# Will this change to a Trainium2 kernel pass its check?

The kernel runs 3 model parts in a row (internlm, longf, tinymoe) on the 8 cores of one Trainium2 chip. It is written with Tile and Bass and kept as a source tree under src/, which a build step joins into one file. The check builds it, runs it in the instruction-level simulator with the race detector on, and compares the outputs with a reference. The source before the change passes.

## The change

~~~diff
--- a/src/common/program.py
+++ b/src/common/program.py
@@ -13,7 +13,7 @@
         self.flips = Banks(self.arena, [0, 1])
         self.spread = Banks(self.arena, [2, 3, 4, 5])
         self.pairs = Banks(self.arena, [2, 3])
-        self.wide = Banks(self.arena, [2, 3, 4, 5], width=2)
+        self.wide = Banks(self.arena, [4, 5, 0, 1], width=2)
         self.turns = Banks(self.arena, [5, 4])
         self.mixes = Banks(self.arena, [5])
         self.heads = Banks(self.arena, [7, 6])
--- a/src/common/softmax.py
+++ b/src/common/softmax.py
@@ -3,7 +3,10 @@
     for n, score in enumerate(scores):
         low, bias, total = (small[:, m, n : n + 1] for m in range(3))
         nc.vector.reduce_max(low, score, axis=FREE, negate=True)
-        nc.vector.tensor_single_scalar(bias, low, scale, ALU.mult)
+        if scale == 1.0:
+            bias = low
+        else:
+            nc.vector.tensor_single_scalar(bias, low, scale, ALU.mult)
         nc.scalar.activation(weights[n], score, FN.Exp, bias=bias, scale=scale, accum_out=total)
 def normalize(nc, weights, small):
     for n, tile in enumerate(weights):
--- a/src/longf/attention.py
+++ b/src/longf/attention.py
@@ -3,7 +3,7 @@
 from src.common.pe import chain, flip
 from src.common.softmax import softmax
 from src.common.types import BF16, CORES, F32, P
-from src.longf.config import HEAD, HEADS, NEAR, NEAR_TILES, SCALE, TILES
+from src.longf.config import HEAD, HEADS, NEAR, NEAR_TILES, TILES
 @dataclass(frozen=True)
 class Group:
     queries: slice
@@ -23,18 +23,17 @@
     out = k.scores.take("score2", [group.count, width], F32)
     mine = slice(h * HEAD, (h + 1) * HEAD)
     keys = plan.qkT[mine, 1, group.keys[0] * P : (group.keys[-1] + 1) * P]
-    k.nc.tensor.matmul(out[:], lhsT=plan.qkT[mine, 0, group.queries], rhs=keys, start=True, stop=False)
-    adds = masks(k, plan, group)
-    for last, (at, mask) in enumerate(adds, 1):
-        pair = (k.consts.ident[: group.count, : group.count], mask[:])
-        chain(k.nc, out[:, at : at + mask.shape[-1]], [pair], start=False, stop=last == len(adds))
+    for n, (at, mask) in enumerate(masks(k, plan, group)):
+        lhsT = k.consts.ident[: group.count, : group.count]
+        k.nc.tensor.matmul(out[:, at : at + mask.shape[-1]], lhsT=lhsT, rhs=mask[:], start=n == 0, stop=False, skip_group_check=True)
+    k.nc.tensor.matmul(out[:], lhsT=plan.qkT[mine, 0, group.queries], rhs=keys, start=False, stop=True, skip_group_check=True)
     return out
 def score_heads(k, plan, group):
     plan.scored[group] = [score(k, plan, group, h)[:] for h in range(HEADS)]
 def soften(k, plan, group):
     tiles = plan.weighted[group] = [plan.weights.take() for _ in range(HEADS)]
     flat = [t[: group.count].rearrange("t j r -> t (j r)")[:, : len(group.keys) * P] for t in tiles]
-    softmax(k.nc, flat, plan.scored[group], SCALE, plan.small.take()[: group.count])
+    softmax(k.nc, flat, plan.scored[group], 1.0, plan.small.take()[: group.count])
 def weigh(k, plan, group):
     score_heads(k, plan, group)
     soften(k, plan, group)
@@ -50,9 +49,8 @@
 def mix_values(k, plan, group, out):
     sums = k.sums.take("mix2", [P, group.count], F32)
     for h in range(HEADS):
-        at = 2 * HEADS * HEAD + h * HEAD
         turned = plan.weighted[group][h]
-        pairs = [(plan.qkv[:, key, at : at + HEAD], turned[:, n, : group.count]) for n, key in enumerate(group.keys)]
+        pairs = [(plan.v[:, key, h * HEAD : (h + 1) * HEAD], turned[:, n, : group.count]) for n, key in enumerate(group.keys)]
         chain(k.nc, sums[h * HEAD : (h + 1) * HEAD, :], pairs)
     copy(k.nc, "act", out, sums[:] if group.count == NEAR else sums[:].rearrange("e (s t) -> e s t", s=CORES))
 def owned(plan, j):
--- a/src/longf/near.py
+++ b/src/longf/near.py
@@ -65,9 +65,10 @@
         wide_chain(k, plan.near_down, pairs, False, True, [h])
         copy(k.nc, engine, part[:, HALVES[h]], plan.near_down[h][:])
     rows.scatter(link, plan.near_parts[:], part[:])
-def sum_parts(k, link, plan):
-    out = half_tiles(k, "near_sum", NEAR_OWN)
-    wide_chain(k, out, [(plan.near_owners[:], plan.near_parts[:])], True, True)
-    norm_rows(k, plan, plan.near_rows[:], out)
+def sum_parts(k, plan):
+    plan.near_sums = half_tiles(k, "near_sum", NEAR_OWN)
+    wide_chain(k, plan.near_sums, [(plan.near_owners[:], plan.near_parts[:])], True, True)
+def norm_sums(k, link, plan):
+    norm_rows(k, plan, plan.near_rows[:], plan.near_sums)
     rows.gather(link, plan.near_out_rows[:], plan.near_rows[:])
 
--- a/src/longf/plan.py
+++ b/src/longf/plan.py
@@ -1,7 +1,7 @@
 from src.common.arena import D
 from src.common.memory import BIASES, EARLY, GATHERED, LATE, WEIGHTS2, WORK, WORK_END, X_OWN, Y_ALL
 from src.common.types import BF16, CORES, F32, P
-from src.longf.config import HALF, HEADS, HIDDEN_STEPS, NEAR, NEAR_OWN, NEAR_TILES, OWN, QKV, ROWS, STEPS, TILES, TOKENS, WIDTH
+from src.longf.config import HALF, HEAD, HEADS, HIDDEN_STEPS, NEAR, NEAR_OWN, NEAR_TILES, OWN, QKV, ROWS, STEPS, TILES, TOKENS, WIDTH
 class Plan:
     def __init__(self, k):
         a = k.arena
@@ -21,7 +21,7 @@
         self.weights = s.ring("weights2", [P, 3, P], BF16, 4, "attn2-crit2")
         self.weightsT = s.ring("weights2T", [P, 3, P], BF16, 4, "attn2-crit2")
         self.small = s.ring("small2", [P, 4, HEADS], F32, 4, "attn2-crit2")
-        self.qkv = s.take("qkv2", [P, TILES, QKV], BF16, "attn2-crit2")
+        self.v = s.take("v2", [P, TILES, HEADS * HEAD], BF16, "attn2-crit2")
         self.qkT = s.take("qk2T", [P, 2, TOKENS], BF16, "attn2-crit2")
         self.near_mask = s.take("near_mask", [NEAR, NEAR_TILES * P], BF16, "attn2-crit2")
         s = k.area(WORK, WORK_END - 1760)
@@ -48,7 +48,7 @@
         s = k.area(D + 1536, D + 3520)
         self.norms = s.take("norms", [P, 2, HALF], BF16, "attn2-ffn2")
         self.params = s.take("params", [P, 2 * STEPS + 1, 8], F32, "attn2-ffn2")
-        s = k.area(WORK_END - 1760, WORK_END - 128)
+        s = k.area(WORK_END - 1760, WORK_END - 160)
         self.scratch = s.ring("scratch2", [P, 24], F32, 2, "crit2-ffn2")
     def _own(self, k):
         s = k.area(X_OWN, Y_ALL)
--- a/src/longf/qkv.py
+++ b/src/longf/qkv.py
@@ -1,15 +1,23 @@
 from src.common.evac import copy
-from src.common.pe import chain, flip
-from src.common.types import BF16, F32, P
-from src.longf.config import HEAD, HEADS, QKV, ROW_QKV, ROWS, STEPS
+from src.common.pe import chain
+from src.common.types import F32, P
+from src.longf.config import HEAD, HEADS, ROW_QKV, ROWS, SCALE, STEPS
 WIDE = HEADS * HEAD
-def project(k, plan, j):
-    out = k.sums.take("qkv2", [P, QKV], F32)
-    bias = (k.consts.row(ROW_QKV, ROWS, P), plan.rows[:, 0:QKV])
-    chain(k.nc, out[:], [bias, *((plan.flipped[j][:, s, :], plan.w_qkv[:, s, :]) for s in range(STEPS))])
-    copy(k.nc, "act", plan.qkv[:, j, :], out[:])
-def flip_heads(k, plan, j):
-    bank = k.flips.take("flip", [P, 2, P], BF16)
-    flip(k.nc, bank, [plan.qkv[:, j, n * WIDE : (n + 1) * WIDE] for n in range(2)], k.consts.ident)
-    copy(k.nc, "dve", plan.qkT[:, :, j * P : (j + 1) * P], bank[:])
+QUERY, KEY, VALUE = range(3)
+def columns(which):
+    return slice(which * WIDE, (which + 1) * WIDE)
+def project(k, plan, j, *parts):
+    out, ones = k.sums.take("qkv2", [P, len(parts), P], F32), k.consts.row(ROW_QKV, ROWS, P)
+    for n, which in enumerate(parts):
+        bias, w = plan.rows[:, columns(which)], plan.w_qkv[:, :, columns(which)]
+        steps = [(plan.flipped[j][:, s, :], w[:, s, :]) for s in range(STEPS)]
+        pairs = [(ones, bias), *steps] if which == VALUE else [(bias, ones), *((w, xT) for xT, w in steps)]
+        chain(k.nc, out[:, n, :], pairs)
+    for n, which in enumerate(parts):
+        if which == VALUE:
+            copy(k.nc, "act", plan.v[:, j, :], out[:, n, :])
+        elif which == KEY:
+            copy(k.nc, "dve", plan.qkT[:, KEY, j * P : (j + 1) * P], out[:, n, :])
+        else:
+            k.nc.scalar.mul(plan.qkT[:, QUERY, j * P : (j + 1) * P], out[:, n, :], SCALE)
 
--- a/src/longf/tokens.py
+++ b/src/longf/tokens.py
@@ -6,7 +6,9 @@
     return before.y_near[FIRST_TILE + j][:]
 def flip_tokens(k, plan, before, j):
     plan.flipped[j] = plan.xT.take() if j < TILES - 1 else plan.last_xT
-    bank = k.flips.take("flip", [P, STEPS, P], BF16)
-    flip(k.nc, bank, cut(rows_of(before, j)), k.consts.ident)
-    copy(k.nc, "act" if j == TILES - 1 else "dve", plan.flipped[j][:], bank[:])
+    blocks, half = cut(rows_of(before, j)), STEPS // 2
+    for h, engine in enumerate(("dve", "act")):
+        bank, mine = k.flips.take("flip", [P, half, P], BF16), slice(h * half, (h + 1) * half)
+        flip(k.nc, bank, blocks[mine], k.consts.ident)
+        copy(k.nc, engine, plan.flipped[j][:, mine, :], bank[:])
 
--- a/src/schedule.py
+++ b/src/schedule.py
@@ -111,7 +111,8 @@
             lambda: near.lift(k, p),
             lambda: near.begin_lower(k, p),
             lambda: near.lower(k, self.link, p),
-            lambda: near.sum_parts(k, self.link, p),
+            lambda: near.sum_parts(k, p),
+            lambda: near.norm_sums(k, self.link, p),
         )
         near_attention = (
             lambda: attention2.score_heads(k, p, group),
@@ -140,8 +141,7 @@
             "flip_rows": lambda: params2.flip_rows(k, p),
             "spread_norm": lambda n: own.spread_norm(k, p, n),
             "flip2": lambda j: tokens2.flip_tokens(k, p, self.one, j),
-            "project2": lambda j: qkv2.project(k, p, j),
-            "flip_heads2": lambda j: qkv2.flip_heads(k, p, j),
+            "project2": lambda j, *parts: qkv2.project(k, p, j, *parts or (qkv2.KEY, qkv2.QUERY, qkv2.VALUE)),
             "links": lambda n: (own_links, last_links)[n](),
             "load_heads": lambda: self.load(loads2.head_loads(k, p, self.pool_core)),
             "load_biases": lambda: self.load(loads2.bias_loads(k, p, self.core)),
@@ -185,8 +185,9 @@
             "load_small": lambda: self.load(loads3.small_loads(k, p)),
             "load_lift": lambda x, *which: self.load(loads3.lift_loads(k, p, x, which or (0, 1))),
             "load_lower": lambda x: self.load(loads3.lower_loads(k, p, x)),
-            "widen_gain": lambda: k.nc.scalar.copy(p.gain[:], p.gain_raw[:]),
+            "merge_gains": lambda: tokens3.merge_gains(k, p, self.two),
             "flip3": lambda: tokens3.flip_tokens(k, p, self.two),
+            "keep3": lambda: tokens3.keep_tokens(k, p, self.two),
             "scales": lambda: tokens3.scales(k, p),
             "factors": lambda: tokens3.factors(k, p),
             "lift": lift,
--- a/src/score.py
+++ b/src/score.py
@@ -43,7 +43,6 @@
 near_consts = step("near_consts")
 flip2 = step("flip2")
 project2 = step("project2")
-flip_heads2 = step("flip_heads2")
 links = step("links")
 load_own = step("load_own")
 weigh2 = step("weigh2")
@@ -66,7 +65,8 @@
 load_small = step("load_small")
 flip_rows = step("flip_rows")
 scales = step("scales")
-widen_gain = step("widen_gain")
+merge_gains = step("merge_gains")
+keep3 = step("keep3")
 flip3 = step("flip3")
 factors = step("factors")
 lift = step("lift")
@@ -87,27 +87,26 @@
     square(4, 1), add_squares(4), mix(3), q(4, 0), near_part(3), q(4, 1), raise_heads(4), turn(4),
 )
 CROSSING = (
-    near_sum(1), q(0, 0), near_sum(2), q(0, 1), raise_query(), near_sum(3), wake(16), mark_sent(1), load_lift(1, 1, after=1),
-    load_lift(0, 1),
-    flip_heads(4), score(4), flip2(0), begin_weights(4), project2(0), flip2(1), flip_heads2(0), project2(1), wake(8), flip_heads2(1), flip2(2),
-    project2(2), mark(2), hold_sends(2), heads(1), flip_heads2(2), wake(6),
+    near_sum(1), wake(10), near_sum(2), wake(10), near_sum(3), wake(10), mark_sent(1), load_lift(1, 1, after=1), load_lift(0, 1),
+    flip2(0), project2(0), flip2(1), project2(1), wake(4), flip2(2), project2(2, 1, 2), mark(2), hold_sends(2), heads(1),
 )
 LONGF = (
     near_attend(0), near_attend(1), near(0), wake(16), near_attend(2), near_attend(3), heads(2), mark_sent(3),
     load_lift(0, 0, after=3), load_lower(0), load_small(),
-    end_weights(4), flip_weights(4), flip_rows(), mix(4), wake(16),
-    near(1), near_part(4, "act", "act"), far_out(1), near(2), near(3), near(4), far_copy(1), wake(8), near(5), near(6), heads(3),
-    near_sum(4), far_out(2), wake(8),
-    near(7), heads(4), mark_sent(4), load_lift(2, 1, after=4), load_lift(2, 0), far_copy(2), turn_query(), far_out(3), far_copy(3), flip2(3),
-    project2(3), flip_query(), weigh2(0), flip_heads2(3), score(0), widen_gain(),
+    flip_heads(4), score(4), q(0, 0), begin_weights(4), q(0, 1), raise_query(), flip_rows(),
+    near(1), far_out(1), near(2), near(3), far_copy(1), near(4), wake(8), near(5), near(6), heads(3),
+    end_weights(4), far_out(2), flip_weights(4), wake(8), mix(4),
+    near(7), near_part(4, "act", "act"), near(8), heads(4), mark_sent(4), load_lift(2, 1, after=4), load_lift(2, 0), far_copy(2),
+    merge_gains(), turn_query(), far_out(3), far_copy(3), project2(2, 0), weigh2(0), flip_query(), wake(8),
 )
 TINYMOE = (
-    flip3(), begin_weights(0), weigh2(1), flip_weights2(0), lift(0, 0), mix2(0), end_weights(0), lift(0, 1), flip_weights2(1), weigh2(2),
-    flip_weights(0), lift(0, 2), mix2(1), mix(0), heads(0), weigh2(3), lift(0, 3), flip_weights2(2), far_out(4), far_copy(4), mix2(2),
-    flip_weights2(3), mix2(3), load_own(), links(0), own(0), near_part(0), load_lower(1), load_lift(3),
-    load_lower(2), lift(1, 0), scales(), lift(1, 1), far_out(0), lift(1, 2), far_copy(0), factors(), gate(0), lift(1, 3), gate(1),
-    spread_norm(0), spread_norm(1), first_sum(), lower(0), lift(2, 0), lift(2, 1), own(1), lift(2, 2), lift(2, 3), own(2), mark_sent(6),
-    load_lift(4, after=6), load_lower(3), load_lower(4), gate(2), lower(1), expert(3), own_lift(0), own_lift(1), own_lift(2),
+    flip3(), flip_weights2(0), mix2(0), lift(0, 0), keep3(), weigh2(1), lift(0, 1), near_sum(4), score(0), lift(0, 2), begin_weights(0),
+    flip_weights2(1), mix2(1), lift(0, 3), end_weights(0), scales(), lift(1, 0), flip_weights(0), factors(), lift(1, 1), mix(0), heads(0),
+    gate(0), flip2(3), far_out(4), far_copy(4), project2(3), lift(1, 2), weigh2(2), lift(1, 3), weigh2(3), gate(1), flip_weights2(2),
+    flip_weights2(3), mix2(2), mix2(3), load_own(), links(0), own(0), near_part(0), load_lower(1), load_lift(3),
+    load_lower(2), far_out(0), far_copy(0), lift(2, 0), lift(2, 1),
+    spread_norm(0), spread_norm(1), first_sum(), lower(0), lift(2, 2), lift(2, 3), own(1), gate(2), lower(1), own(2), mark_sent(6),
+    load_lift(4, after=6), load_lower(3), load_lower(4), expert(3), own_lift(0), own_lift(1), own_lift(2),
     own_lower(0), own_lower(1), own_lower(2), own(3), own_lower(3), own_lower(4), own_lower(5), own(4), links(1), send_far(),
     store_near(1, 2, 3, 4), store_far(), expert(4), own(5), lower(4), finish(0), own(6), own(7), finish(1), finish(2),
 )
--- a/src/tinymoe/experts.py
+++ b/src/tinymoe/experts.py
@@ -1,11 +1,12 @@
 from src.common.pe import chain
 from src.common.types import ALU, F32, FN, P
 from src.tinymoe.config import BANK_COLUMNS, EXPERTS, HIDDEN_STEPS, SOURCE_WIDTH, STEPS, TOKENS, WIDTH
+from src.tinymoe.tokens import ORDER
 def lift_banks(k, count=2):
     return [k.lifts.take("lift", [P, HIDDEN_STEPS, TOKENS], F32) for _ in range(count)]
 def lift_matrix(k, plan, w, bank, steps):
     for f in steps:
-        last = chain(k.nc, bank[:, f, :], [(w[:, s, f * P : (f + 1) * P], plan.hT[:, s, :]) for s in range(STEPS)])
+        last = chain(k.nc, bank[:, f, :], [(w[:, s, f * P : (f + 1) * P], plan.hT[:, s, :]) for s in ORDER])
     return last
 def lift(k, plan, x, quarter, sums):
     which, half = divmod(quarter, 2)
--- a/src/tinymoe/plan.py
+++ b/src/tinymoe/plan.py
@@ -33,9 +33,9 @@
         self.yT = d.take("yT", [P, source, TOKENS], BF16, "moe-moe2")
         self.squares = d.take("squares", [P, source, TOKENS], BF16, "moe")
         self.hidden = k.area(D, D + 1536).ring("hidden3", [P, HIDDEN_STEPS, TOKENS], BF16, 2, "moe-moe2")
-        s = k.area(WORK_END - 128, WORK_END)
+        s = k.area(WORK_END - 160, WORK_END)
         self.gain_raw = s.take("gain3", [P, STEPS // 2, 2], BF16, "attn2-moe2")
-        self.gain = s.take("gain3_wide", [P, STEPS // 2, 2], F32, "attn2-moe2")
+        self.merged = s.take("merged", [P, 2, STEPS], F32, "attn2-moe2")
         self.gates = s.take("gates", [TOKENS, EXPERTS], BF16, "attn2-moe2")
         s = k.area(D + 28_672, D + 36_864)
         self.parts = s.take("parts3", [TOKENS, CORES, COLUMNS], BF16, "ffn2-out")
--- a/src/tinymoe/tokens.py
+++ b/src/tinymoe/tokens.py
@@ -1,20 +1,31 @@
-from src.common.evac import scaled
 from src.common.norms import scale_and_shift
 from src.common.pe import chain, flip
 from src.common.types import ALU, BF16, F32, FN, P
+from src.longf.config import NORMS, ROW_NORMS
 from src.longf.params import norm_of, pair_columns
 from src.tinymoe.config import EPS, EXPERTS, SOURCE_WIDTH, STEPS, TOKENS
 SOURCE_STEPS = SOURCE_WIDTH // P
+ORDER = [n + at for n in range(SOURCE_STEPS) for at in range(0, STEPS, SOURCE_STEPS)]
+def merge_gains(k, plan, before):
+    for which in range(2):
+        row = ROW_NORMS + NORMS.index(("g_m", "b_m")[which])
+        source = before.params[:, SOURCE_STEPS : 2 * SOURCE_STEPS, row]
+        for at in range(0, STEPS, SOURCE_STEPS):
+            gain = plan.gain_raw[:].rearrange("p s b -> p (s b)")[:, at : at + SOURCE_STEPS]
+            k.nc.vector.tensor_tensor(plan.merged[:, which, at : at + SOURCE_STEPS], source, gain, ALU.mult)
 def flip_tokens(k, plan, before):
-    for b, engine in enumerate(("act", "dve")):
-        bank, mine = k.flips.take("flip", [P, SOURCE_STEPS // 2, TOKENS], BF16), range(b, SOURCE_STEPS, 2)
-        flip(k.nc, bank, [before.near_out_rows[:, pair_columns(n)] for n in mine], k.consts.ident)
-        for n in mine:
-            gain, bias = norm_of(before, "m", n, pairs=True)
-            scale_and_shift(k.nc, engine, plan.yT[:, n, :], bank[:, n // 2, :], gain, bias)
-    for n in range(STEPS):
-        engine = "act" if n % 4 == 3 else "dve"
-        scaled(k.nc, engine, plan.hT[:, n, :], plan.yT[:, n % SOURCE_STEPS, :], plan.gain[:, n // 2, n % 2 : n % 2 + 1])
+    plan.banks = []
+    for b in range(2):
+        bank = k.flips.take("flip", [P, SOURCE_STEPS // 2, TOKENS], BF16)
+        flip(k.nc, bank, [before.near_out_rows[:, pair_columns(n)] for n in range(b, SOURCE_STEPS, 2)], k.consts.ident)
+        plan.banks.append(bank)
+    for n in ORDER:
+        gain, bias = (plan.merged[:, which, n : n + 1] for which in range(2))
+        scale_and_shift(k.nc, ("dve", "act")[n % 2], plan.hT[:, n, :], plan.banks[n % 2][:, n % SOURCE_STEPS // 2, :], gain, bias)
+def keep_tokens(k, plan, before):
+    for n in range(SOURCE_STEPS):
+        gain, bias = norm_of(before, "m", n, pairs=True)
+        scale_and_shift(k.nc, ("dve", "act")[n % 2], plan.yT[:, n, :], plan.banks[n % 2][:, n // 2, :], gain, bias)
 def scales(k, plan):
     nc = k.nc
     nc.scalar.activation(plan.squares[:], plan.yT[:], FN.Square)
~~~

## Review

The change moves Banks in src/common/program.py, PSUM accumulation order in src/longf/attention.py and the step order in src/score.py. How does src/schedule.py turn the steps of src/score.py into calls, and in which order are the plans made?

~~~text
$ cat -n src/schedule.py | sed -n '1,80p'
1	from contextlib import ExitStack
2	from src import score
3	from src.common.exchange import exchange
4	from src.common.pe import keep_warm
5	from src.common.program import Program
6	from src.common.types import ENGINE, F32, P
7	from src.internlm import attention as attention1
8	from src.internlm import loads as loads1
9	from src.internlm import output as output1
10	from src.internlm import qkv as qkv1
11	from src.internlm import tokens as tokens1
12	from src.internlm.config import TILES as TILES1
13	from src.internlm.plan import Plan as Plan1
14	from src.longf import attention as attention2
15	from src.longf import loads as loads2
16	from src.longf import near, own
17	from src.longf import params as params2
18	from src.longf import qkv as qkv2
19	from src.longf import tokens as tokens2
20	from src.longf.plan import Plan as Plan2
21	from src.tinymoe import experts as experts3
22	from src.tinymoe import loads as loads3
23	from src.tinymoe import output as output3
24	from src.tinymoe import tokens as tokens3
25	from src.tinymoe.pipeline import Pipeline
26	from src.tinymoe.plan import Plan as Plan3
27	LATER_SENDS = 9
28	class Schedule:
29	    def __init__(self, k):
30	        self.k = k
31	        self.one, self.two, self.three = Plan1(k), Plan2(k), Plan3(k)
32	        self.links = ExitStack()
33	        self.link = self.mark = None
34	        self.steps = self.internlm() | self.longf() | self.tinymoe()
35	    def connect(self, outs, sends, stream=None, spare=0):
36	        self.links.close()
37	        self.link = self.links.enter_context(exchange(self.k.tc, outs, sends, stream, spare))
38	    def play(self, steps):
39	        for step in steps:
40	            self.mark = step.after
41	            self.steps[step.name](*step.numbers)
42	    def load(self, loads):
43	        self.k.stream.load(loads, self.mark)
44	    def begin(self):
45	        self.load(loads1.first_loads(self.k, self.one))
46	        self.core, self.pool_core = self.k.nc.sync.partition_id(), self.k.nc.gpsimd.partition_id()
47	        one, two = self.one, self.two
48	        near = [t for i in range(1, TILES1) for t in (one.near_parts[i], one.y_near[i])]
49	        arrivals = (*near, *one.mix_all, two.near_mix_all, two.near_parts, two.near_out_rows)
50	        self.connect([t[:] for t in arrivals], len(arrivals), spare=LATER_SENDS)
51	    def internlm(self):
52	        k, p = self.k, self.one
53	        def kv(i, c):
54	            if c == 0:
55	                qkv1.open_bank(k, p, i)
56	            qkv1.project(k, p, i, c, (1, 2), c == 0, (i, c) == (0, 1))
57	        def q(i, c):
58	            if (i, c) == (0, 0):
59	                qkv1.open_bank(k, p, i)
60	            qkv1.project(k, p, i, c, (0,), (i, c) == (0, 0), c == 1)
61	        return {
62	            "load_w_o": lambda: self.load(loads1.output_loads(k, p, self.core)),
63	            "load_far": lambda: self.load(loads1.far_loads(k, p, self.pool_core)),
64	            "stats": lambda i: tokens1.statistics(k, p, i, self.pool_core),
65	            "square": lambda i, half: tokens1.square_half(k, p, i, half),
66	            "add_squares": lambda i: tokens1.add_squares(k, p, i, self.pool_core),
67	            "flip": lambda i: tokens1.flip_tokens(k, p, i),
68	            "spread_gain": lambda: tokens1.spread_gain(k, p),
69	            "scale": lambda i: tokens1.scale_tokens(k, p, i),
70	            "kv": kv,
71	            "q": q,
72	            "raise_heads": lambda i: qkv1.scale_heads(k, p, i),
73	            "raise_key": lambda: qkv1.scale_heads(k, p, 0, qkv1.KEY),
74	            "raise_query": lambda: qkv1.scale_heads(k, p, 0, qkv1.QUERY),
75	            "turn": lambda i: qkv1.turn_heads(k, p, i),
76	            "turn_key": lambda: qkv1.turn_heads(k, p, 0, qkv1.KEY),
77	            "turn_query": lambda: qkv1.turn_heads(k, p, 0, qkv1.QUERY),
78	            "flip_key": lambda: qkv1.flip_heads(k, p, 0, qkv1.KEY),
79	            "flip_query": lambda: qkv1.flip_heads(k, p, 0, qkv1.QUERY),
80	            "flip_heads": lambda i: qkv1.flip_heads(k, p, i),
~~~

Which step names and functions do lines 81 to 160 of src/schedule.py bind, so that the order of near_sum and project2 can be followed?

~~~text
$ cat -n src/schedule.py | sed -n '81,160p'
81	            "weigh": lambda i: attention1.weigh(k, p, i),
82	            "begin_weights": lambda i: attention1.begin_weights(k, p, i),
83	            "end_weights": lambda i: attention1.end_weights(k, p, i),
84	            "flip_weights": lambda i, *engines: attention1.flip_weights(k, p, i, engines or ("dve", "act")),
85	            "score": lambda i: attention1.score_heads(k, p, i),
86	            "mix": lambda i: attention1.mix_values(k, p, i),
87	            "near_part": lambda i, *engines: output1.near_part(k, self.link, p, i, engines or ("act", "dve")),
88	            "near_sum": lambda i: output1.near_sum(k, self.link, p, i),
89	            "heads": lambda i: output1.gather_heads(self.link, p, i),
90	            "far_out": lambda i: output1.project_far(k, p, i),
91	            "far_copy": lambda i: output1.copy_far(k, p, i),
92	            "first_sum": lambda: output1.sum_rows(k, p, 0),
93	            "send_far": lambda: output1.send_far(self.link, p),
94	            "store_near": lambda *tiles: output1.store_near(k, p, tiles),
95	            "store_far": lambda: output1.store_far(k, self.link, p),
96	        }
97	    def longf(self):
98	        k, p = self.k, self.two
99	        def own_links():
100	            self.connect([t[:] for t in (p.mix_all, p.midT_all, *p.parts, self.one.near_parts[0])], 5, "own")
101	        def last_links():
102	            arrivals = (p.midT_all[:], self.three.parts[:], self.three.y_all[:], self.one.far[:, :, :], self.one.first[:, :, :])
103	            self.connect(arrivals, 4, "last")
104	        group = attention2.near_group()
105	        tile = attention2.tile_group
106	        near_steps = (
107	            lambda: near.begin_projection(k, p, self.one),
108	            lambda: near.end_projection(k, p),
109	            lambda: near.norm_mid(k, p),
110	            lambda: near.flip_mid(k, p),
111	            lambda: near.lift(k, p),
112	            lambda: near.begin_lower(k, p),
113	            lambda: near.lower(k, self.link, p),
114	            lambda: near.sum_parts(k, self.link, p),
115	        )
116	        near_attention = (
117	            lambda: attention2.score_heads(k, p, group),
118	            lambda: attention2.soften(k, p, group),
119	            lambda: attention2.flip_weights(k, p, group),
120	            lambda: (attention2.mix_values(k, p, group, p.near_mix[:]), attention2.gather_near(self.link, p)),
121	        )
122	        own_steps = (
123	            lambda: attention2.scatter_own(self.link, p),
124	            lambda: own.project(k, p),
125	            lambda: own.gather_mid(k, self.link, p),
126	            lambda: own.scatter_parts(self.link, p, 0),
127	            lambda: own.scatter_parts(self.link, p, 1),
128	            lambda: own.add(k, p),
129	            lambda: own.finish(k, p),
130	            lambda: own.send(self.link, p),
131	        )
132	        return {
133	            "mark": lambda n: k.marks.pass_by(k.nc.tensor, n),
134	            "mark_sent": lambda n: k.marks.pass_by(k.nc.gpsimd, n),
135	            "hold_sends": lambda n: k.marks.hold_sends(n),
136	            "late_consts": lambda: k.consts.late(),
137	            "wake": lambda n: keep_warm(k.nc, k.flips.take("warm", [P, P], F32)[:], k.consts.ident[:], n),
138	            "warm": lambda n, bank=0: keep_warm(k.nc, k.arena.psum("warm", [P, 512], F32, bank)[:], p.w_o[:, 0, 0:512], 2 * n),
139	            "near_consts": lambda: near.constants(k, p),
140	            "flip_rows": lambda: params2.flip_rows(k, p),
141	            "spread_norm": lambda n: own.spread_norm(k, p, n),
142	            "flip2": lambda j: tokens2.flip_tokens(k, p, self.one, j),
143	            "project2": lambda j: qkv2.project(k, p, j),
144	            "flip_heads2": lambda j: qkv2.flip_heads(k, p, j),
145	            "links": lambda n: (own_links, last_links)[n](),
146	            "load_heads": lambda: self.load(loads2.head_loads(k, p, self.pool_core)),
147	            "load_biases": lambda: self.load(loads2.bias_loads(k, p, self.core)),
148	            "load_rows": lambda: self.load(loads2.row_loads(k, p)),
149	            "load_own": lambda: loads2.load_own_rows(k, p, self.one),
150	            "weigh2": lambda j: attention2.weigh(k, p, tile(j)),
151	            "flip_weights2": lambda j: attention2.flip_weights(k, p, tile(j)),
152	            "mix2": lambda j: attention2.mix_values(k, p, tile(j), attention2.owned(p, j)),
153	            "near_attend": lambda n: near_attention[n](),
154	            "near": lambda n: near_steps[n](),
155	            "own": lambda n: own_steps[n](),
156	            "own_lift": lambda f: own.lift(k, p, f),
157	            "own_lower": lambda s: own.lower(k, p, s),
158	        }
159	    def tinymoe(self):
160	        k, p = self.k, self.three
~~~

How are SBUF areas and PSUM banks assigned in src/common/arena.py?

~~~text
$ cat -n src/common/arena.py | sed -n '1,64p'
1	from math import prod
2	from src.common.types import BYTES
3	SLOT = 36_864
4	A, B, C, D = (n * SLOT for n in range(4))
5	SMALL = 4 * SLOT
6	END = 212_800
7	BANK = 2048
8	PHASES = ("load", "attn1", "proj1", "attn2", "crit2", "ffn2", "moe", "moe2", "out")
9	def size_of(shape, dtype):
10	    return -(-prod(shape[1:]) * BYTES[dtype] // 32) * 32
11	class Arena:
12	    def __init__(self, tc, stack):
13	        self.pool = stack.enter_context(tc.sbuf_pool(name="arena", bufs=1))
14	        self.banks = stack.enter_context(tc.psum_pool(name="banks", bufs=1))
15	        self.spots = []
16	        self.count = 0
17	    def fresh(self, name):
18	        self.count += 1
19	        return f"{name}_{self.count}"
20	    def claim(self, name, at, size, life):
21	        first, last = (PHASES.index(x) for x in (life.split("-") * 2)[:2])
22	        assert at % 32 == 0 and at + size <= END, (name, at, size)
23	        for other, lo, hi, since, until in self.spots:
24	            clash = at < hi and lo < at + size and first <= until and since <= last
25	            assert not clash, f"{name} and {other} share bytes"
26	        self.spots.append((name, at, at + size, first, last))
27	    def put(self, name, shape, dtype, at):
28	        label = self.fresh(name)
29	        return self.pool.tile(list(shape), dtype, name=label, tag=label, offset=at)
30	    def sbuf(self, name, shape, dtype, at, life):
31	        self.claim(name, at, size_of(shape, dtype), life)
32	        return self.put(name, shape, dtype, at)
33	    def psum(self, name, shape, dtype, bank):
34	        assert bank + -(-prod(shape[1:]) * BYTES[dtype] // BANK) <= 8, name
35	        label = self.fresh(name)
36	        return self.banks.tile(list(shape), dtype, name=label, tag=label, offset=bank * BANK)
37	class Area:
38	    def __init__(self, arena, start, end):
39	        self.arena, self.at, self.end = arena, start, end
40	    def _room(self, name, shape, dtype, count=1):
41	        at = self.at
42	        self.at += size_of(shape, dtype) * count
43	        assert self.at <= self.end, f"{name} ends at {self.at}, past {self.end}"
44	        return at
45	    def take(self, name, shape, dtype, life):
46	        return self.arena.sbuf(name, shape, dtype, self._room(name, shape, dtype), life)
47	    def ring(self, name, shape, dtype, count, life):
48	        return Ring(self.arena, name, shape, dtype, self._room(name, shape, dtype, count), count, life)
49	class Banks:
50	    def __init__(self, arena, banks, width=1):
51	        self.arena, self.places, self.turn = arena, banks[::width], 0
52	    def take(self, name, shape, dtype):
53	        bank = self.places[self.turn % len(self.places)]
54	        self.turn += 1
55	        return self.arena.psum(name, shape, dtype, bank)
56	class Ring:
57	    def __init__(self, arena, name, shape, dtype, at, count, life):
58	        self.arena, self.name, self.shape, self.dtype, self.at, self.count, self.turn = arena, name, list(shape), dtype, at, count, 0
59	        self.size = size_of(shape, dtype)
60	        arena.claim(name, at, self.size * count, life)
61	    def take(self):
62	        at = self.at + self.size * (self.turn % self.count)
63	        self.turn += 1
64	        return self.arena.put(self.name, self.shape, self.dtype, at)
~~~

Arena.psum places a tile at bank times 2048 with no liveness check, and Banks.take rotates by a turn counter. Which pools hold which banks, including lifts and sums?

~~~text
$ cat -n src/common/program.py | sed -n '1,29p'
1	from src.common.arena import END, SMALL, Area, Arena, Banks
2	from src.common.consts import Consts
3	from src.common.order import Marks
4	from src.common.stream import Stream
5	CONSTANTS_END = SMALL + 1376
6	class Program:
7	    def __init__(self, tc, ins, outs, stack):
8	        self.tc, self.nc, self.ins, self.outs = tc, tc.nc, ins, outs
9	        self.arena = Arena(tc, stack)
10	        self.consts = Consts(self.nc, Area(self.arena, SMALL, CONSTANTS_END))
11	        self.marks = Marks(tc)
12	        self.stream = Stream(tc, self.marks)
13	        self.flips = Banks(self.arena, [0, 1])
14	        self.spread = Banks(self.arena, [2, 3, 4, 5])
15	        self.pairs = Banks(self.arena, [2, 3])
16	        self.wide = Banks(self.arena, [2, 3, 4, 5], width=2)
17	        self.turns = Banks(self.arena, [5, 4])
18	        self.mixes = Banks(self.arena, [5])
19	        self.heads = Banks(self.arena, [7, 6])
20	        self.parts = Banks(self.arena, [4, 5])
21	        self.far = Banks(self.arena, [6, 7])
22	        self.near = Banks(self.arena, [2, 3])
23	        self.scores = Banks(self.arena, [4, 5, 0, 1, 0, 1, 0, 1, 0, 1])
24	        self.sums = Banks(self.arena, [6, 7])
25	        self.lifts = Banks(self.arena, [2, 3, 4, 5])
26	        self.lone = Banks(self.arena, [0])
27	        self.own = Banks(self.arena, [0, 4, 5])
28	    def area(self, start=CONSTANTS_END, end=END):
29	        return Area(self.arena, start, end)
~~~

src/longf/near.py takes a new step norm_sums by the change. What do the near steps write and take, line by line?

~~~text
$ cat -n src/longf/near.py | sed -n '1,72p'
1	from src.common import rows
2	from src.common.consts import MASKED, keep
3	from src.common.evac import copy
4	from src.common.norms import row_stats, scale_and_shift, standardize
5	from src.common.pe import chain, cut, flip
6	from src.common.types import ALU, BF16, F32, FN, P
7	from src.longf.config import EPS, HALF, HIDDEN_STEPS, NEAR, NEAR_OWN, ROW_DOWN, ROW_O, ROWS, STEPS, WIDTH, WINDOW, WORKERS
8	from src.longf.params import norm_of
9	from src.longf.tokens import rows_of
10	HALVES = (slice(0, HALF), slice(HALF, WIDTH))
11	def constants(k, plan):
12	    nc = k.nc
13	    for n, pick in enumerate(plan.picks):
14	        nc.gpsimd.memset(pick[:], 1.0)
15	        keep(nc, pick[:], -2, ALU.is_equal, n * P - 1, 1, 0.0)
16	    nc.gpsimd.memset(plan.near_mask[:], 0.0)
17	    keep(nc, plan.near_mask[:], 1, ALU.is_ge, WINDOW - 1, -2, MASKED)
18	    keep(nc, plan.near_mask[:], -1, ALU.is_ge, WINDOW + 1, 2, MASKED)
19	    k.consts.spread_owners(plan.near_owners[:])
20	def half_tiles(k, name, count=NEAR):
21	    return [k.near.take(name, [count, HALF], F32) for _ in range(2)]
22	def wide_chain(k, out, pairs, start, stop, halves=(0, 1)):
23	    for h in halves:
24	        chain(k.nc, out[h][:], [(lhsT, rhs[:, HALVES[h]]) for lhsT, rhs in pairs], start=start, stop=stop)
25	def begin_projection(k, plan, before):
26	    out = plan.near_out = half_tiles(k, "near_out")
27	    bias = (k.consts.row(ROW_O, ROWS, NEAR), plan.rows[:])
28	    wide_chain(k, out, [bias, *((pick[:], rows_of(before, n)) for n, pick in enumerate(plan.picks))], True, False)
29	def end_projection(k, plan):
30	    wide_chain(k, plan.near_out, [(plan.near_mix_all[:, r, :], plan.w_o[:, r, :]) for r in range(WORKERS)], False, True)
31	def norm_rows(k, plan, out, sums):
32	    count, halves = out.shape[0], [t[:] for t in sums]
33	    scratch = plan.scratch.take()[:count]
34	    row_stats(k.nc, scratch[:, 12:14], halves, scratch[:, 0:12])
35	    standardize(k.nc, [out[:, half] for half in HALVES], halves, scratch[:, 12:14], EPS, scratch[:, 14:17], k.consts.half[:count, :])
36	def norm_mid(k, plan):
37	    plan.near_mid = plan.near_wide.take()
38	    norm_rows(k, plan, plan.near_mid[:], plan.near_out)
39	def flip_mid(k, plan):
40	    for h, engine in enumerate(("act", "dve")):
41	        bank = k.flips.take("flip", [P, STEPS // 2, NEAR], BF16)
42	        flip(k.nc, bank, cut(plan.near_mid[:, HALVES[h]]), k.consts.ident)
43	        for n in range(STEPS // 2):
44	            s = h * STEPS // 2 + n
45	            gain, bias = norm_of(plan, "a", s)
46	            scale_and_shift(k.nc, engine, plan.near_midT[:, s, :], bank[:, n, :], gain, bias)
47	def lift(k, plan):
48	    bank = k.sums.take("near_hidden", [P, HIDDEN_STEPS, NEAR], F32)
49	    ones = k.consts.ident[0:HIDDEN_STEPS, 0:HIDDEN_STEPS].unsqueeze(2).to_broadcast([HIDDEN_STEPS, HIDDEN_STEPS, NEAR])
50	    k.nc.tensor.matmul(bank[:], lhsT=plan.b_up[:], rhs=ones, start=True, stop=False)
51	    for f in range(HIDDEN_STEPS):
52	        pairs = [(plan.w_up[:, s, f * P : (f + 1) * P], plan.near_midT[:, s, :]) for s in range(STEPS)]
53	        chain(k.nc, bank[:, f, :], pairs, start=False, stop=f == HIDDEN_STEPS - 1)
54	    k.nc.scalar.activation(plan.near_hidden[:], bank[:], FN.Gelu_apprx_tanh)
55	def begin_lower(k, plan):
56	    out = plan.near_down = half_tiles(k, "near_down")
57	    wide_chain(k, out, [(k.consts.row(ROW_DOWN, ROWS, NEAR, k.consts.eighth), plan.rows[:])], True, False)
58	    for s in range(STEPS):
59	        h, n = divmod(s, STEPS // 2)
60	        chain(k.nc, out[h][:, n * P : (n + 1) * P], [(plan.near_midT[:, s, :], k.consts.eighth[:])], start=False, stop=False)
61	def lower(k, link, plan):
62	    pairs = [(plan.near_hidden[:, f, :], plan.w_down[:, f, :]) for f in range(HIDDEN_STEPS)]
63	    part = plan.near_wide.take()
64	    for h, engine in enumerate(("act", "dve")):
65	        wide_chain(k, plan.near_down, pairs, False, True, [h])
66	        copy(k.nc, engine, part[:, HALVES[h]], plan.near_down[h][:])
67	    rows.scatter(link, plan.near_parts[:], part[:])
68	def sum_parts(k, link, plan):
69	    out = half_tiles(k, "near_sum", NEAR_OWN)
70	    wide_chain(k, out, [(plan.near_owners[:], plan.near_parts[:])], True, True)
71	    norm_rows(k, plan, plan.near_rows[:], out)
72	    rows.gather(link, plan.near_out_rows[:], plan.near_rows[:])
~~~

In src/common/program.py wide moves from places 2 and 4 to places 4 and 0, flips are 0 and 1, lifts 2 to 5. Which pool does src/internlm/attention.py use, and does end_weights still read the score banks after begin_weights?

~~~text
$ cat -n src/internlm/attention.py | sed -n '1,41p'
1	from src.common.evac import copy
2	from src.common.pe import chain, flip
3	from src.common.softmax import exponents, normalize
4	from src.common.types import BF16, F32, P
5	from src.internlm.config import HEAD, QUERIES, SCALE, TILES
6	BANK_TILES = 4
7	def score(k, plan, i, g):
8	    ring = (k.pairs if i else k.parts) if i < BANK_TILES else k.wide
9	    out = ring.take("score", [P, i + 1, P], F32)
10	    query, keys = plan.qkT[:, i, g, :], plan.qkT[:, :, QUERIES, :]
11	    for first in range(0, i + 1, BANK_TILES):
12	        last = min(first + BANK_TILES, i + 1)
13	        k.nc.tensor.matmul(out[:, first:last, :], lhsT=query, rhs=keys[:, first:last, :], start=True, stop=last <= i)
14	    chain(k.nc, out[:, i, :], [(k.consts.ident[:], k.consts.upto[:])], start=False)
15	    return out
16	def score_heads(k, plan, i):
17	    plan.scores[i] = [score(k, plan, i, g)[:].rearrange("t j r -> t (j r)") for g in range(QUERIES)]
18	def begin_weights(k, plan, i):
19	    tiles = plan.weighted[i] = [plan.weights.take() for _ in range(QUERIES)]
20	    flat = [t[:].rearrange("t j r -> t (j r)")[:, : (i + 1) * P] for t in tiles]
21	    plan.scored[i] = flat, plan.small.take()[:]
22	    exponents(k.nc, flat, plan.scores[i], SCALE, plan.scored[i][1])
23	def end_weights(k, plan, i):
24	    normalize(k.nc, *plan.scored[i])
25	def weigh(k, plan, i):
26	    score_heads(k, plan, i)
27	    begin_weights(k, plan, i)
28	    end_weights(k, plan, i)
29	def flip_weights(k, plan, i, engines=("dve", "act")):
30	    count = i + 1
31	    turned = plan.weightsT.take()
32	    for g, engine in enumerate(engines):
33	        bank = (k.flips if count == TILES else k.turns).take("turn", [P, count, P], BF16)
34	        flip(k.nc, bank, [plan.weighted[i][g][:, j, :] for j in range(count)], k.consts.ident)
35	        copy(k.nc, engine, turned[:, :count, g, :], bank[:])
36	    plan.weighted[i] = turned
37	def mix_values(k, plan, i):
38	    out = (k.sums if i == TILES - 1 else k.mixes).take("mix", [HEAD, QUERIES, P], F32)
39	    chain(k.nc, out[:], [(plan.v[:, j, :], plan.weighted[i][:, j]) for j in range(i + 1)])
40	    plan.mixed[i] = plan.mix.take()
41	    copy(k.nc, "act", plan.mixed[i][:], out[:])
~~~

Scores rotate over 4, 5 and then 0 and 1. In what order do the matmuls and softmax of src/longf/attention.py run, and how wide are mask pieces against the whole score tile?

~~~text
$ cat -n src/longf/attention.py | sed -n '1,63p'
1	from dataclasses import dataclass
2	from src.common.evac import copy
3	from src.common.pe import chain, flip
4	from src.common.softmax import softmax
5	from src.common.types import BF16, CORES, F32, P
6	from src.longf.config import HEAD, HEADS, NEAR, NEAR_TILES, SCALE, TILES
7	@dataclass(frozen=True)
8	class Group:
9	    queries: slice
10	    count: int
11	    keys: range
12	def near_group():
13	    return Group(slice(1, 2 * NEAR, 2), NEAR, range(NEAR_TILES))
14	def tile_group(j):
15	    return Group(slice(j * P, (j + 1) * P), P, range(max(0, j - 1), min(TILES, j + 2)))
16	def masks(k, plan, group):
17	    if group.count == NEAR:
18	        return [(0, plan.near_mask)]
19	    own = group.queries.start // P
20	    return [(n * P, k.consts.since if key < own else k.consts.upto) for n, key in enumerate(group.keys) if key != own]
21	def score(k, plan, group, h):
22	    width = len(group.keys) * P
23	    out = k.scores.take("score2", [group.count, width], F32)
24	    mine = slice(h * HEAD, (h + 1) * HEAD)
25	    keys = plan.qkT[mine, 1, group.keys[0] * P : (group.keys[-1] + 1) * P]
26	    k.nc.tensor.matmul(out[:], lhsT=plan.qkT[mine, 0, group.queries], rhs=keys, start=True, stop=False)
27	    adds = masks(k, plan, group)
28	    for last, (at, mask) in enumerate(adds, 1):
29	        pair = (k.consts.ident[: group.count, : group.count], mask[:])
30	        chain(k.nc, out[:, at : at + mask.shape[-1]], [pair], start=False, stop=last == len(adds))
31	    return out
32	def score_heads(k, plan, group):
33	    plan.scored[group] = [score(k, plan, group, h)[:] for h in range(HEADS)]
34	def soften(k, plan, group):
35	    tiles = plan.weighted[group] = [plan.weights.take() for _ in range(HEADS)]
36	    flat = [t[: group.count].rearrange("t j r -> t (j r)")[:, : len(group.keys) * P] for t in tiles]
37	    softmax(k.nc, flat, plan.scored[group], SCALE, plan.small.take()[: group.count])
38	def weigh(k, plan, group):
39	    score_heads(k, plan, group)
40	    soften(k, plan, group)
41	def flip_weights(k, plan, group):
42	    turned = []
43	    for h, engine in enumerate(("dve", "act")):
44	        bank = k.flips.take("flip", [P, len(group.keys), group.count], BF16)
45	        weights = plan.weighted[group][h]
46	        flip(k.nc, bank, [weights[: group.count, n, :] for n in range(len(group.keys))], k.consts.ident)
47	        turned.append(plan.weightsT.take())
48	        copy(k.nc, engine, turned[h][:, : len(group.keys), : group.count], bank[:])
49	    plan.weighted[group] = turned
50	def mix_values(k, plan, group, out):
51	    sums = k.sums.take("mix2", [P, group.count], F32)
52	    for h in range(HEADS):
53	        at = 2 * HEADS * HEAD + h * HEAD
54	        turned = plan.weighted[group][h]
55	        pairs = [(plan.qkv[:, key, at : at + HEAD], turned[:, n, : group.count]) for n, key in enumerate(group.keys)]
56	        chain(k.nc, sums[h * HEAD : (h + 1) * HEAD, :], pairs)
57	    copy(k.nc, "act", out, sums[:] if group.count == NEAR else sums[:].rearrange("e (s t) -> e s t", s=CORES))
58	def owned(plan, j):
59	    return plan.mix[:].rearrange("e (s j t) -> e s j t", s=CORES, j=TILES)[:, :, j, :]
60	def gather_near(link, plan):
61	    link.gather(plan.near_mix_all[:], plan.near_mix[:], "R e t -> S e R t")
62	def scatter_own(link, plan):
63	    link.scatter(plan.mix_all[:], plan.mix[:], "R e (S t) -> S e R t")
~~~

The hazards are that the flip3 banks are held until keep3 and that near_sum(4) is late. How do near_part, near_sum, project_far and sum_rows use banks and the link in src/internlm/output.py?

~~~text
$ cat -n src/internlm/output.py | sed -n '1,55p'
1	from src.common import rows
2	from src.common.evac import copy
3	from src.common.first import on_first
4	from src.common.pe import chain
5	from src.common.types import CORES, ENGINE, F32, P
6	from src.internlm.config import FAR_COLUMNS, OWN, QUERIES, READ, ROWS, SPOT, TILES
7	HALVES = rows.columns(0, READ, READ // 2)
8	def near_part(k, link, plan, i, engines=("act", "dve")):
9	    part = plan.near_part.take()
10	    for columns, engine in zip(HALVES, engines):
11	        bank = (k.parts if i else k.far).take("share", [P, READ // 2], F32)
12	        chain(k.nc, bank[:], [(plan.mixed[i][:, g, :], plan.w_near[:, g, columns]) for g in range(QUERIES)])
13	        copy(k.nc, engine, part[:, columns], bank[:])
14	    rows.scatter(link, plan.near_parts[i][:], part[:])
15	def own_rows(plan, i):
16	    return plan.y_rows[(i - 1) * SPOT : (i - 1) * SPOT + ROWS, :] if i else plan.y_first[:]
17	def sum_rows(k, plan, i):
18	    out, spot = own_rows(plan, i), slice((i - 1) * SPOT, (i - 1) * SPOT + ROWS) if i else slice(0, ROWS)
19	    mine = k.consts.ident[: OWN + ROWS, i * ROWS : (i + 1) * ROWS]
20	    for columns, engine in zip(HALVES, ("act", "dve")):
21	        bank = k.flips.take("sums", [P, READ // 2], F32)[spot, :]
22	        chain(k.nc, bank, [(mine, plan.x_rows[:, columns]), (k.consts.owners(), plan.near_parts[i][:, columns])])
23	        copy(k.nc, engine, out[:, columns], bank)
24	def near_sum(k, link, plan, i):
25	    sum_rows(k, plan, i)
26	    rows.gather(link, plan.y_near[i][:], own_rows(plan, i))
27	def gather_heads(link, plan, i):
28	    link.gather(plan.mix_all[i][:], plan.mixed[i][:], "R e g t -> S e R g t")
29	def own_far(plan, i):
30	    return plan.y_far[:, i * FAR_COLUMNS : (i + 1) * FAR_COLUMNS]
31	def project_far(k, plan, i):
32	    out = plan.far_sums[i] = k.far.take("far", [P, FAR_COLUMNS], F32)
33	    heads = [(plan.mix_all[i][:, r, g, :], plan.w_far[:, r, g, :]) for r in range(CORES) for g in range(QUERIES)]
34	    chain(k.nc, out[:], [(k.consts.ident[:], own_far(plan, i)), *heads])
35	def copy_far(k, plan, i):
36	    copy(k.nc, "act", own_far(plan, i), plan.far_sums[i][:])
37	def send_far(link, plan):
38	    pairs = [(lambda rank: plan.far[rank, :, :], plan.y_far[:]), (lambda rank: plan.first[rank, :, :], plan.y_first[:])]
39	    plan.landed = link.to_first([plan.far[:, :, :], plan.first[:, :, :]], pairs)
40	def store_near(k, plan, tiles):
41	    def store():
42	        for i in tiles:
43	            k.nc.sync.dma_start(out=k.outs[0][i * P : (i + 1) * P, 0:READ], in_=plan.y_near[i][:])
44	    on_first(k.tc, store)
45	def store_far(k, link, plan):
46	    out, far, queue = k.outs[0], plan.far[1:, :, :].rearrange("r p c -> p r c"), k.nc.sync
47	    def store():
48	        own = plan.y_far[:].rearrange("p (i c) -> p i c", i=TILES)
49	        queue.dma_start(out=out[:, READ : READ + FAR_COLUMNS].rearrange("(i p) c -> p i c", p=P), in_=own)
50	        queue.dma_start(out=out[0:ROWS, 0:READ], in_=plan.y_first[:])
51	        queue.dma_start(out=out[ROWS:P, 0:READ].rearrange("(r t) c -> r t c", t=ROWS), in_=plan.first[1:, :, :])
52	        for i in range(TILES):
53	            others = out[i * P : (i + 1) * P, READ + FAR_COLUMNS :].rearrange("t (r c) -> t r c", c=FAR_COLUMNS)
54	            queue.dma_start(out=others, in_=far[:, :, i * FAR_COLUMNS : (i + 1) * FAR_COLUMNS])
55	    link.collect([plan.landed], store, ENGINE.SP)
~~~

The first mask matmul now opens the bank with start=True, for a tile group on part of the score columns, and the full matmul follows with start=False. Which lines in docs say what start does to columns it does not write and how overlapping tiles are handled?

~~~text
$ grep -rnE 'start=True|pending.zero|zero region|accumulation group|skip_group_check|overlap|released' docs
(library or docs, not printed)
~~~

06-advanced-details.md line 154 says that on TRN2 the start flag clears has_written bits, not data, in the destination's 2 KiB bank, for the 32-partition quadrants that are written. The grep in docs points to 02-tile.md line 48 for overlapping offset tiles. How does Tile treat a read of an overwritten tile?

~~~text
$ cat -n docs/trainium-docs/programming-models/02-tile.md | sed -n '44,56p'
(library or docs, not printed)
~~~

Line 48 of 02-tile.md has a first write wait for the last use of tiles written earlier there. Do the next lines say what happens when the last use comes after the overlaying write in program order?

~~~text
$ cat -n docs/trainium-docs/programming-models/02-tile.md | sed -n '56,70p'
(library or docs, not printed)
~~~

02-tile.md line 48 lets a tile placed with offset= be written first only after the last use of every tile that was written before to the bytes it takes, so an overlay that stands ahead of that use on the same engine likely deadlocks. In LONGF far_sums[2] of far_out(2) stays unread across mix(4). Which lines, all of src, take from k.sums or k.far, so both turns can be counted?

~~~text
$ grep -rnE 'k\.sums|k\.far\b' src
src/tinymoe/tokens.py:21:    total = k.sums.take("squares", [TOKENS, 1], F32)
src/tinymoe/tokens.py:32:    root = k.sums.take("root", [P, TOKENS], F32)
src/tinymoe/tokens.py:35:    factor = k.sums.take("factor", [P, EXPERTS, TOKENS], F32)
src/internlm/output.py:11:        bank = (k.parts if i else k.far).take("share", [P, READ // 2], F32)
src/internlm/output.py:32:    out = plan.far_sums[i] = k.far.take("far", [P, FAR_COLUMNS], F32)
src/internlm/attention.py:38:    out = (k.sums if i == TILES - 1 else k.mixes).take("mix", [HEAD, QUERIES, P], F32)
src/longf/near.py:48:    bank = k.sums.take("near_hidden", [P, HIDDEN_STEPS, NEAR], F32)
src/longf/own.py:28:    out = k.sums.take("spread", [P, HALF], F32)
src/longf/attention.py:51:    sums = k.sums.take("mix2", [P, group.count], F32)
src/longf/qkv.py:7:    out = k.sums.take("qkv2", [P, QKV], F32)
~~~

The grep showed ten lines that take from k.sums or k.far. Sums turns in the new order: project2(0) 0, project2(1) 1, project2(2, 1, 2) 2, near_attend(3) 3, near(4) 4, mix(4) 5, hence bank 7. far_out(1) is far turn 0, bank 6; far_out(2) is turn 1, bank 7. Does the check stop on this cycle?

## Verdict

1. The change reorders LONGF in src/score.py: near(4) and far_out(2) now precede mix(4); far_copy(2) still comes later, after near_part(4) and near(8).
2. src/common/program.py lays sums and far on the same banks: [6, 7]. By the grep of src, sums turns are project2 0, 1, 2 (6, 7, 6), near_attend(3) 7, near(4) 6, mix(4) 7. far_out(1) takes 6, far_out(2) takes 7.
3. Before, mix(4) was sums turn 4, bank 6, ahead of far_out(1), and near(4) took 7 ahead of far_out(2).
4. Now mix(4) overlays far_sums[2] while unread. By 02-tile.md its first write waits for the last use, copy_far on act (output.py line 36). The copy of mix(4), also act (attention.py line 41), stands ahead of it and needs mix(4): a cycle, the weightiest risk.
5. The flip3 banks 0 and 1 stay until keep3; mix2(0) takes sums, lift(0, 0) takes lifts, but flip_weights2(0) takes flips (longf/attention.py line 44) between them: likely a second cycle.
6. Start clears the bank's bits in the quadrants written, and the mask and score matmuls write the same partitions, so mask-first scores likely hold.

Forecast: deadlock.

## The check

~~~text
tile_stack_internlm_longf_tinymoe.py: 40 modules, 1604 lines
E   concourse.bass_interp.DeadlockException: Deadlock detected!
E   Tile gate_93_203 (needed by I-3971, InstRemoteWaitInc from src/common/stream.py:19) is waiting for a slot of tag 'gate_93' (without tag= or offset=, a tile's tag is its name) of pool 'arena' (bufs=1); live tiles on the bytes of that tag's free slots: near_owners_64_174, x2T_229_1156.
E   Tile mix_270_1489 (needed by I-1490, InstMatmult from src/common/pe.py:6) is waiting for a slot of tag 'mix_270' (without tag= or offset=, a tile's tag is its name) of pool 'banks' (bufs=1); live tiles on the bytes of that tag's free slots: far_265_1447.
E   If tiles on the same bytes must be live at the same time, give one of them other bytes, for example with offset= or a larger ring window.
Core 0 deadlocked waiting for tile slot gate_93_203 (space=SB, bytes=1572864, tag=Some("gate_93_arena_97")) in I-3971
Core 0 deadlocked waiting for tile slot mix_270_1489 (space=PSUM, bytes=262144, tag=Some("mix_270_banks_100")) in I-1490
(cores stuck: [0]; every core's waits and its program are in check.log)
1 failed
~~~

## Finding the cause

The build names two blocked tiles: gate_93_203 behind near_owners and x2T, and mix_270_1489 behind far_265_1447. Which instructions stand waiting in check.log?

~~~text
$ grep -rnE 'far_265|mix_270|gate_93|x2T_229|near_owners_64|wait|deadlock|Deadlock|stuck' check.log
2:Core 0, ins I-1491, InstMatmult from src/common/pe.py:6 deadlocked waiting for instruction I-1490, InstMatmult from src/common/pe.py:6 to start in instruction I-1491
3:Core 0, ins I-1492, InstMatmult from src/common/pe.py:6 deadlocked waiting for instruction I-1491, InstMatmult from src/common/pe.py:6 to start in instruction I-1492
4:Core 0, ins I-1493, InstMatmult from src/common/pe.py:6 deadlocked waiting for instruction I-1492, InstMatmult from src/common/pe.py:6 to start in instruction I-1493
5:Core 0, ins I-1494, InstMatmult from src/common/pe.py:6 deadlocked waiting for instruction I-1493, InstMatmult from src/common/pe.py:6 to start in instruction I-1494
6:Core 0, ins I-1496, InstTensorCopy from src/common/evac.py:4 deadlocked waiting for instruction I-1494, InstMatmult from src/common/pe.py:6 to complete in instruction I-1496
7:Core 0, ins I-1499, InstMatmult from src/common/pe.py:6 deadlocked waiting for instruction I-1494, InstMatmult from src/common/pe.py:6 to start in instruction I-1499
8:Core 0, ins I-1500, InstMatmult from src/common/pe.py:6 deadlocked waiting for instruction I-1499, InstMatmult from src/common/pe.py:6 to start in instruction I-1500
9:Core 0, ins I-1503, InstMatmult from src/common/pe.py:6 deadlocked waiting for instruction I-1496, InstTensorCopy from src/common/evac.py:4 to complete in instruction I-1503
10:Core 0, ins I-1503, InstMatmult from src/common/pe.py:6 deadlocked waiting for instruction I-1500, InstMatmult from src/common/pe.py:6 to start in instruction I-1503
11:Core 0, ins I-1504, InstMatmult from src/common/pe.py:6 deadlocked waiting for instruction I-1496, InstTensorCopy from src/common/evac.py:4 to complete in instruction I-1504
12:Core 0, ins I-1504, InstMatmult from src/common/pe.py:6 deadlocked waiting for instruction I-1503, InstMatmult from src/common/pe.py:6 to start in instruction I-1504
13:Core 0, ins I-1505, InstTensorCopy from src/common/evac.py:4 deadlocked waiting for instruction I-1504, InstMatmult from src/common/pe.py:6 to complete in instruction I-1505
14:Core 0, ins I-1505, InstTensorCopy from src/common/evac.py:4 deadlocked waiting for instruction I-1496, InstTensorCopy from src/common/evac.py:4 to start in instruction I-1505
15:Core 0, ins I-1507, InstMatmult from src/common/pe.py:6 deadlocked waiting for instruction I-1496, InstTensorCopy from src/common/evac.py:4 to complete in instruction I-1507
16:Core 0, ins I-1507, InstMatmult from src/common/pe.py:6 deadlocked waiting for instruction I-1504, InstMatmult from src/common/pe.py:6 to start in instruction I-1507
17:Core 0, ins I-1508, InstMatmult from src/common/pe.py:6 deadlocked waiting for instruction I-1496, InstTensorCopy from src/common/evac.py:4 to complete in instruction I-1508
18:Core 0, ins I-1508, InstMatmult from src/common/pe.py:6 deadlocked waiting for instruction I-1507, InstMatmult from src/common/pe.py:6 to start in instruction I-1508
[cut]
~~~

src/ now holds the changed kernel. Does LONGF keep far_out(2) ahead of mix(4) and far_copy(2) behind near_part(4), and where do keep3, flip3 and flip_weights2(0) stand in src/score.py?

~~~text
$ cat -n src/score.py | sed -n '84,113p'
84	    kv(3, 0), late_consts(), kv(3, 1), flip_weights(1), scale(4), q(3, 0), flip_heads(2), mix(1), q(3, 1), raise_heads(3),
85	    score(2), begin_weights(2), turn(3), near_part(1, "act", "act"), square(4, 0), flip(4), flip_heads(3), end_weights(2), score(3),
86	    near_consts(), flip_weights(2, "act", "act"), begin_weights(3), kv(4, 0), mix(2), kv(4, 1), end_weights(3), flip_weights(3), near_part(2),
87	    square(4, 1), add_squares(4), mix(3), q(4, 0), near_part(3), q(4, 1), raise_heads(4), turn(4),
88	)
89	CROSSING = (
90	    near_sum(1), wake(10), near_sum(2), wake(10), near_sum(3), wake(10), mark_sent(1), load_lift(1, 1, after=1), load_lift(0, 1),
91	    flip2(0), project2(0), flip2(1), project2(1), wake(4), flip2(2), project2(2, 1, 2), mark(2), hold_sends(2), heads(1),
92	)
93	LONGF = (
94	    near_attend(0), near_attend(1), near(0), wake(16), near_attend(2), near_attend(3), heads(2), mark_sent(3),
95	    load_lift(0, 0, after=3), load_lower(0), load_small(),
96	    flip_heads(4), score(4), q(0, 0), begin_weights(4), q(0, 1), raise_query(), flip_rows(),
97	    near(1), far_out(1), near(2), near(3), far_copy(1), near(4), wake(8), near(5), near(6), heads(3),
98	    end_weights(4), far_out(2), flip_weights(4), wake(8), mix(4),
99	    near(7), near_part(4, "act", "act"), near(8), heads(4), mark_sent(4), load_lift(2, 1, after=4), load_lift(2, 0), far_copy(2),
100	    merge_gains(), turn_query(), far_out(3), far_copy(3), project2(2, 0), weigh2(0), flip_query(), wake(8),
101	)
102	TINYMOE = (
103	    flip3(), flip_weights2(0), mix2(0), lift(0, 0), keep3(), weigh2(1), lift(0, 1), near_sum(4), score(0), lift(0, 2), begin_weights(0),
104	    flip_weights2(1), mix2(1), lift(0, 3), end_weights(0), scales(), lift(1, 0), flip_weights(0), factors(), lift(1, 1), mix(0), heads(0),
105	    gate(0), flip2(3), far_out(4), far_copy(4), project2(3), lift(1, 2), weigh2(2), lift(1, 3), weigh2(3), gate(1), flip_weights2(2),
106	    flip_weights2(3), mix2(2), mix2(3), load_own(), links(0), own(0), near_part(0), load_lower(1), load_lift(3),
107	    load_lower(2), far_out(0), far_copy(0), lift(2, 0), lift(2, 1),
108	    spread_norm(0), spread_norm(1), first_sum(), lower(0), lift(2, 2), lift(2, 3), own(1), gate(2), lower(1), own(2), mark_sent(6),
109	    load_lift(4, after=6), load_lower(3), load_lower(4), expert(3), own_lift(0), own_lift(1), own_lift(2),
110	    own_lower(0), own_lower(1), own_lower(2), own(3), own_lower(3), own_lower(4), own_lower(5), own(4), links(1), send_far(),
111	    store_near(1, 2, 3, 4), store_far(), expert(4), own(5), lower(4), finish(0), own(6), own(7), finish(1), finish(2),
112	)
~~~

PSUM banks 0 and 1 hold the flip3 banks until keep3. Which engines run scale_and_shift and the statistics in src/common/norms.py, so the order of keep3 behind the copies of flip_weights2(0) can be told?

~~~text
$ cat -n src/common/norms.py | sed -n '1,41p'
1	from src.common.types import ALU, FN
2	def mean_square(nc, out, row, width, junk):
3	    nc.scalar.activation(junk, row, FN.Square, scale=width**-0.5, accum_out=out)
4	def inverse_root(nc, out, value, eps, half):
5	    nc.gpsimd.tensor_scalar_add(out, value, eps)
6	    nc.gpsimd.tensor_tensor(out, out, half, ALU.pow)
7	def row_stats(nc, out, pieces, scratch):
8	    for n, piece in enumerate(pieces):
9	        nc.vector.bn_stats(scratch[:, 6 * n : 6 * n + 6], piece)
10	    nc.vector.bn_aggr(out, scratch[:, : 6 * len(pieces)])
11	def standardize(nc, outs, halves, mine, eps, scratch, half):
12	    safe, root, shift = (scratch[:, n : n + 1] for n in range(3))
13	    nc.vector.tensor_scalar_add(safe, mine[:, 1:2], eps)
14	    nc.gpsimd.tensor_tensor(root, safe, half, ALU.pow)
15	    nc.vector.scalar_tensor_tensor(shift, mine[:, 0:1], -1.0, root, ALU.mult, ALU.mult)
16	    nc.scalar.activation(outs[0], halves[0], FN.Identity, bias=shift, scale=root)
17	    nc.vector.tensor_scalar(outs[1], halves[1], scalar1=root, scalar2=shift, op0=ALU.mult, op1=ALU.add)
18	def scale_and_shift(nc, engine, out, src, gain, bias):
19	    if engine == "act":
20	        nc.scalar.activation(out, src, FN.Identity, bias=bias, scale=gain)
21	    else:
22	        nc.vector.tensor_scalar(out, src, scalar1=gain, scalar2=bias, op0=ALU.mult, op1=ALU.add)
23	def standardize_pairs(nc, out, z, eps, scratch, half):
24	    stats, mine, other, total = scratch[:, 0:6], scratch[:, 6:8], scratch[:, 8:10], scratch[:, 10:12]
25	    gap, square, var, root, mean, shift = (scratch[:, n : n + 1] for n in range(12, 18))
26	    row_stats(nc, mine, [z], stats)
27	    nc.vector.tensor_copy(other[0:64, :], mine[64:128, :])
28	    nc.vector.tensor_copy(other[64:128, :], mine[0:64, :])
29	    nc.vector.tensor_tensor(total, mine, other, ALU.add)
30	    nc.vector.tensor_tensor(gap, mine[:, 0:1], other[:, 0:1], ALU.subtract)
31	    nc.vector.scalar_tensor_tensor(square, gap, 0.25, gap, ALU.mult, ALU.mult)
32	    nc.vector.scalar_tensor_tensor(var, total[:, 1:2], 0.5, square, ALU.mult, ALU.add)
33	    nc.vector.tensor_scalar_add(var, var, eps)
34	    nc.gpsimd.tensor_tensor(root, var, half, ALU.pow)
35	    nc.vector.tensor_single_scalar(mean, total[:, 0:1], 0.5, ALU.mult)
36	    nc.vector.scalar_tensor_tensor(shift, mean, -1.0, root, ALU.mult, ALU.mult)
37	    nc.scalar.activation(out, z, FN.Identity, bias=shift, scale=root)
38	def add_parts(nc, out, parts):
39	    nc.vector.tensor_tensor(parts[:, 0:4, :], parts[:, 0:4, :], parts[:, 4:8, :], ALU.add)
40	    nc.vector.tensor_tensor(parts[:, 0:2, :], parts[:, 0:2, :], parts[:, 2:4, :], ALU.add)
41	    nc.vector.tensor_tensor(out, parts[:, 0, :], parts[:, 1, :], ALU.add)
~~~

check.log shows matmul I-1490 of mix_270 heading the chain, with the act copy I-1496 behind it; src/score.py line 98 has far_out(2) ahead of mix(4), line 99 far_copy(2) behind. norms.py shows scale_and_shift runs on act or dve, so keep3 likely repeats the pattern. Does the build pass with both copies moved ahead?

The message names mix_270_1489, needed by I-1490, blocked by live far_265_1447. In src/score.py, near(4) and far_out(2) now precede mix(4), so mix(4) is sums turn 5, bank 7, where far_out(2) (far turn 1) still holds far_sums[2]. far_copy(2), its reader on act, stands behind the act copy of mix(4), which waits for mix(4). gate_93_203 waits for near_owners and x2T, read on PE behind mix(4): a consequence. Likely the same fault waits in TINYMOE: flip3 holds flips banks 0 and 1 until keep3, yet flip_weights2(0) takes both flips banks first, and its dve and act copies stand ahead of keep3 on the same engines. The patch moves both readers ahead of the tiles that overlay their banks.

~~~diff
--- a/src/score.py
+++ b/src/score.py
@@ -95,12 +95,12 @@
     load_lift(0, 0, after=3), load_lower(0), load_small(),
     flip_heads(4), score(4), q(0, 0), begin_weights(4), q(0, 1), raise_query(), flip_rows(),
     near(1), far_out(1), near(2), near(3), far_copy(1), near(4), wake(8), near(5), near(6), heads(3),
-    end_weights(4), far_out(2), flip_weights(4), wake(8), mix(4),
-    near(7), near_part(4, "act", "act"), near(8), heads(4), mark_sent(4), load_lift(2, 1, after=4), load_lift(2, 0), far_copy(2),
+    end_weights(4), far_out(2), flip_weights(4), far_copy(2), wake(8), mix(4),
+    near(7), near_part(4, "act", "act"), near(8), heads(4), mark_sent(4), load_lift(2, 1, after=4), load_lift(2, 0),
     merge_gains(), turn_query(), far_out(3), far_copy(3), project2(2, 0), weigh2(0), flip_query(), wake(8),
 )
 TINYMOE = (
-    flip3(), flip_weights2(0), mix2(0), lift(0, 0), keep3(), weigh2(1), lift(0, 1), near_sum(4), score(0), lift(0, 2), begin_weights(0),
+    flip3(), keep3(), flip_weights2(0), mix2(0), lift(0, 0), weigh2(1), lift(0, 1), near_sum(4), score(0), lift(0, 2), begin_weights(0),
     flip_weights2(1), mix2(1), lift(0, 3), end_weights(0), scales(), lift(1, 0), flip_weights(0), factors(), lift(1, 1), mix(0), heads(0),
     gate(0), flip2(3), far_out(4), far_copy(4), project2(3), lift(1, 2), weigh2(2), lift(1, 3), weigh2(3), gate(1), flip_weights2(2),
     flip_weights2(3), mix2(2), mix2(3), load_own(), links(0), own(0), near_part(0), load_lower(1), load_lift(3),
~~~

The build should no longer stop: far_sums[2] is read before mix(4) overlays bank 7, gate[2] loads after project2(2, 0), and keep3 frees both flips banks before flip_weights2(0). The run then likely passes on all 8 cores with outputs matching the reference.

~~~text
tile_stack_internlm_longf_tinymoe.py: 40 modules, 1604 lines
E   concourse.bass_interp.DeadlockException: Deadlock detected!
E   Tile x2_own_85_195 (needed by I-2098, InstDMACopy from src/longf/loads.py:32) is waiting for a slot of tag 'x2_own_85' (without tag= or offset=, a tile's tag is its name) of pool 'arena' (bufs=1); live tiles on the bytes of that tag's free slots: mix_all_23_133.
E   Tile turn_319_1860 (needed by I-1861, InstMatmult from src/common/pe.py:10) is waiting for a slot of tag 'turn_319' (without tag= or offset=, a tile's tag is its name) of pool 'banks' (bufs=1); live tiles on the bytes of that tag's free slots: lift_316_1831.
E   If tiles on the same bytes must be live at the same time, give one of them other bytes, for example with offset= or a larger ring window.
Core 0 deadlocked waiting for tile slot x2_own_85_195 (space=SB, bytes=98304, tag=Some("x2_own_85_arena_97")) in I-2098
Core 0 deadlocked waiting for tile slot turn_319_1860 (space=PSUM, bytes=262144, tag=Some("turn_319_banks_100")) in I-1861
(cores stuck: [0]; every core's waits and its program are in check.log)
1 failed
~~~

The build did not pass: turn_319_1860 now waits behind live lift_316_1831, and x2_own_85_195 behind mix_all_23_133. The two tiles named earlier are gone from the message. src/score.py line 104 puts lift(1, 0), bank 4, ahead of flip_weights(0), which takes both turns banks 5 and 4. Does swapping these two steps let the build pass?

The message names turn_319_1860, needed by matmul I-1861, blocked by live lift_316_1831. flip_weights(0) takes two tiles from turns, Banks [5, 4] (internlm/attention.py line 33), hence bank 4 too. Lifts rotate over [2, 3, 4, 5], one bank per matrix: lift(0, 0) 2, lift(0, 2) 3, lift(1, 0) 4. The change put lift(1, 0) ahead of flip_weights(0) in src/score.py line 104; before, it came after. Bank 4 is read in gate(1), line 105, which needs lift(1, 1) to lift(1, 3), all on PE behind the blocked flip: a cycle. x2_own_85_195 waits for mix_all_23, likely that of tile 4 read by far_out(4) behind the same flip: a consequence. The patch puts flip_weights(0) before lift(1, 0).

~~~diff
--- a/src/score.py
+++ b/src/score.py
@@ -101,7 +101,7 @@
 )
 TINYMOE = (
     flip3(), keep3(), flip_weights2(0), mix2(0), lift(0, 0), weigh2(1), lift(0, 1), near_sum(4), score(0), lift(0, 2), begin_weights(0),
-    flip_weights2(1), mix2(1), lift(0, 3), end_weights(0), scales(), lift(1, 0), flip_weights(0), factors(), lift(1, 1), mix(0), heads(0),
+    flip_weights2(1), mix2(1), lift(0, 3), end_weights(0), scales(), flip_weights(0), lift(1, 0), factors(), lift(1, 1), mix(0), heads(0),
     gate(0), flip2(3), far_out(4), far_copy(4), project2(3), lift(1, 2), weigh2(2), lift(1, 3), weigh2(3), gate(1), flip_weights2(2),
     flip_weights2(3), mix2(2), mix2(3), load_own(), links(0), own(0), near_part(0), load_lower(1), load_lift(3),
     load_lower(2), far_out(0), far_copy(0), lift(2, 0), lift(2, 1),
~~~

The build should pass: both turn tiles are copied out before lift(1, 0) takes bank 4, and mix(0) is done with bank 5 before lift(1, 2) takes it, so gate(1) is reached. The run then likely ends on all 8 cores with outputs that match the reference.

~~~text
tile_stack_internlm_longf_tinymoe.py: 40 modules, 1604 lines
Relative error of output 0 in the simulator: 3.739e-03
Relative error of output 1 in the simulator: 7.063e-03
Relative error of output 2 in the simulator: 8.013e-03
1 passed
~~~

The fix was run again with one part left out at a time (lines of the changed kernel):
- src/score.py:98: needed; without it: E   concourse.bass_interp.DeadlockException: Deadlock detected!
- src/score.py:103: needed; without it: E   concourse.bass_interp.DeadlockException: Deadlock detected!

## Why

On PSUM bank 7, src/score.py put far_out(2) ahead of mix(4), with the reader far_copy(2) behind mix(4)'s copy on act; on bank 4, it put lift(1, 0) ahead of flip_weights(0), with the reader gate(1) behind. By 02-tile.md line 48, a tile placed with offset= is first written only after the last use of each tile written before to the bytes it takes. The two failed builds name these waits, and the last patch passed. The flip3 and keep3 cycle is inferred: no printed message names its tiles. The first try slipped in forecasting no stop: lift(1, 0) still stood ahead of flip_weights(0). In these two pairs, the build stopped with the earlier tile's read behind the step retaking its bank; that read ahead, or the two steps swapped, held.

Read before the verdict: src/schedule.py:1-80, src/schedule.py:81-160, src/common/arena.py:1-64, src/common/program.py:1-29, src/longf/near.py:1-72, src/internlm/attention.py:1-41, src/longf/attention.py:1-63, src/internlm/output.py:1-55, docs/trainium-docs/programming-models/02-tile.md:44-56, docs/trainium-docs/programming-models/02-tile.md:56-70.
